# Will this change to a Trainium2 kernel pass its check?

The kernel runs 3 model parts in a row (bertb, ebf, cerebras) on the 8 cores of one Trainium2 chip. It is written with Tile and Bass and kept as a source tree under src/, which a build step joins into one file. The check builds it, runs it in the instruction-level simulator with the race detector on, and compares the outputs with a reference. The source before the change passes.

## The change

~~~diff
--- a/src/bertb/attend.py
+++ b/src/bertb/attend.py
@@ -19,7 +19,7 @@
         nc.tensor.wait_ge(att["mx"], j - 1)
     for b in range(2):
         key = 640 * half + 320 * b
-        op = nc.tensor.matmul(banks[:, b, 0:320], k.t[f"q{head}"][0:64, q : q + m], k.t[f"k{head}"][0:64, key : key + 320], start=True, stop=True)
+        op = nc.tensor.matmul(banks[:, b, 0:320], k.t[f"q{head}"][:, q : q + m], k.t[f"k{head}"][:, key : key + 320], start=True, stop=True)
     op.then_inc(att["sc"], 1)
     nc.vector.wait_ge(att["sc"], j + 1)
     nc.vector.tensor_reduce(k.t["pm"][0:m, j % 8 : j % 8 + 1], banks[:, :, 0:320], AX.XY, ALU.max).then_inc(att["mx"], 1)
@@ -109,7 +109,8 @@
     nc, s = k.nc, k.s
     nc.tensor.wait_ge(s.act, n.act)
     nc.tensor.wait_ge(s.dve, n.dve)
-    nc.tensor.wait_ge(s.pool, n.pool)
+    nc.tensor.wait_ge(s.pool, 12)
+    nc.scalar.preload_act_table_set("natural_log_exp_and_others")
     nc.scalar.wait_ge(s.pe, n.pe)
     nc.vector.wait_ge(s.pe, n.pe)
     nc.vector.memset(k.t["mixa"][:, T:], 0.0)
@@ -140,6 +141,7 @@
 def windows_of_a(k, n):
     nc, s, t = k.nc, k.s, k.t
     nc.gpsimd.wait_ge(s.att["mv"], 3)
+    nc.gpsimd.wait_ge(s.pool, n.pool)
     send = t["send"][0:64]
     nc.gpsimd.tensor_copy(send[:, :, 0:64], t["mixa"][:, 0:SEG0].rearrange("p (r q) -> p r q", r=8)).then_inc(s.pool, 1)
     segs = windows(t["mixa"], SEG0 - 4, 40).rearrange("p (g r) q -> p g r q", g=3)
--- a/src/bertb/ffn.py
+++ b/src/bertb/ffn.py
@@ -12,6 +12,7 @@
     nc, s, t = k.nc, k.s, k.t
     wo = [k.u[f"bertb_wo{h}"] for h in range(2)]
     nc.tensor.wait_ge(s.first["own"], 64)
+    nc.tensor.wait_ge(s.first["rows0"], 32)
     nc.tensor.wait_ge(s.att["mx"], 2 * 16)
     for i in ORDER:
         m = TILES[i][1]
--- a/src/bertb/load.py
+++ b/src/bertb/load.py
@@ -1,23 +1,23 @@
 from concourse import bass
 from src.bertb.config import D, SEG0, SEGS, WIN
 from src.bertb.plan import B_DOWN, B_O
-from src.common import vec
-def rows_act(k):
+def first_act(k):
     nc, s, rows = k.nc, k.s, k.t["rows0"]
+    for i, name in enumerate(("bertb_w_q", "bertb_w_k", "bertb_w_v")):
+        nc.scalar.dma_start(out=k.t["wraw"][:, i], in_=k.ins[name][:, :].rearrange("(k p) n -> p k n", p=128)).then_inc(s.first["wqkv"], 16)
     for i, name in enumerate(("bertb_b_q", "bertb_b_k", "bertb_b_v")):
         nc.scalar.dma_start(out=rows[0:1, 192 * i : 192 * i + 192], in_=bass.AP(k.ins[name], 0, [[192, 1], [1, 192]])).then_inc(s.first["row"], 16)
-    for col, name in ((B_O, "bertb_b_o"), (B_DOWN, "bertb_b_down")):
-        nc.scalar.dma_start(out=rows[0:1, col : col + D], in_=bass.AP(k.ins[name], 0, [[D, 1], [1, D]])).then_inc(s.first["row"], 16)
-    vec.load(nc, s, k.ins, k.t["vec_rows"])
-    for i, name in enumerate(("bertb_g_m", "bertb_b_m")):
-        nc.scalar.dma_start(out=k.t["gm_bm"][:, i, :], in_=bass.AP(k.ins[name], 0, [[0, 120], [1, D]])).then_inc(s.first["bcast"], 16)
 def first_sync(k):
-    nc, s, x = k.nc, k.s, k.ins["bertb_x"]
-    for i, name in enumerate(("bertb_w_q", "bertb_w_k", "bertb_w_v")):
-        nc.sync.dma_start(out=k.t["wraw"][:, i], in_=k.ins[name][:, :].rearrange("(k p) n -> p k n", p=128)).then_inc(s.first["wqkv"], 16)
-    tiles = x[:, :].rearrange("(t p) d -> p t d", p=128)
+    nc, s = k.nc, k.s
+    tiles = k.ins["bertb_x"][:, :].rearrange("(t p) d -> p t d", p=128)
     for i in range(5):
         nc.sync.dma_start(out=k.t["xs"][:, 2 * i : 2 * i + 2, :], in_=tiles[:, 2 * i : 2 * i + 2, :]).then_inc(s.first[f"x{i}"], 16)
+def rows_sync(k):
+    nc, s = k.nc, k.s
+    for col, name in ((B_O, "bertb_b_o"), (B_DOWN, "bertb_b_down")):
+        nc.sync.dma_start(out=k.t["rows0"][0:1, col : col + D], in_=bass.AP(k.ins[name], 0, [[D, 1], [1, D]])).then_inc(s.first["rows0"], 16)
+    for i, name in enumerate(("bertb_g_m", "bertb_b_m")):
+        nc.sync.dma_start(out=k.t["gm_bm"][:, i, :], in_=bass.AP(k.ins[name], 0, [[0, 120], [1, D]])).then_inc(s.first["bcast"], 16)
 def own_sync(k, pid):
     nc, s, x, own, pad = k.nc, k.s, k.ins["bertb_x"], k.t["own"], k.dram["xpad"]
     last = SEG0 + 256 * (SEGS - 1) - 4
--- a/src/bertb/output.py
+++ b/src/bertb/output.py
@@ -8,7 +8,4 @@
         for g in range(3):
             row = 512 + 256 * g + 32 * rank
             to_rank0(out[row : row + 32, :], y0[40 * g + 4 : 40 * g + 36, 1, :], "out0")
-        if rank == 0:
-            k.nc.gpsimd.wait_ge(k.s.rx["out0"], SENDS * sum(exchange.engines(r) for r in range(8)))
-        k.nc.gpsimd.wait_ge(k.s.tx, exchange.ARRIVED + SENDS * exchange.engines(rank))
 
--- a/src/bertb/plan.py
+++ b/src/bertb/plan.py
@@ -10,11 +10,11 @@
         ("xT", [128, 6, PAD], BF16, 15360),
         ("wraw", [128, 3, 6, 192], BF16, 30816),
         ("wab", [128, 3, 6, 128], BF16, 37728),
-        ("ka", [65, T], BF16, 42336),
-        ("kb", [65, T], BF16, 44896),
-        ("qa", [65, T], BF16, 47456),
+        ("ka", [128, T], BF16, 42336),
+        ("kb", [128, T], BF16, 44896),
+        ("qa", [128, T], BF16, 47456),
         ("qbn", [64, PAD], BF16, 50016),
-        ("qb", [65, 8 * HALF], BF16, 52608),
+        ("qb", [128, 8 * HALF], BF16, 52608),
         ("vab", [128, 10, 2, 128], BF16, 54080),
         ("recv", [128, 8, LOC], BF16, 59200),
         ("rows0", [1, 2496], BF16, 62144),
--- a/src/bertb/project.py
+++ b/src/bertb/project.py
@@ -3,27 +3,35 @@
 from src.bertb.plan import AB, RAW
 from src.common.types import ACT, ALU
 CHUNKS = ((0, 512), (512, 512), (1024, 256))
-SELECT = 16
+SELECT = 12
+def frames(k, n):
+    nc, s, t = k.nc, k.s, k.t
+    nc.gpsimd.wait_ge(s.pool, n.pool)
+    for name in ("qa", "ka", "kb", "qb"):
+        nc.gpsimd.memset(t[name][64:128, :], 0.0).then_inc(s.pool, 1)
+    nc.gpsimd.wait_ge(s.pool, n.pool + 4)
+    for head in range(2):
+        nc.gpsimd.memset(t["vab"][:, :, head, HEAD:], 1.0).then_inc(s.pool, 1)
+    nc.gpsimd.wait_ge(s.pool, n.pool + 6)
+    for name in ("ka", "kb"):
+        nc.gpsimd.memset(t[name][64:65, :], 1.0).then_inc(s.pool, 1)
+    return n._replace(pool=n.pool + 8)
 def select(k, n):
     nc, s, t = k.nc, k.s, k.t
     h, not_h = 0, 1
-    nc.vector.memset(t["ka"][64:65, :], 1.0).then_inc(s.dve, 1)
-    nc.vector.memset(t["kb"][64:65, :], 1.0).then_inc(s.dve, 1)
-    for head in range(2):
-        nc.vector.memset(t["vab"][:, :, head, HEAD:], 1.0).then_inc(s.dve, 1)
     raw = t["rows0"][0:1, RAW:AB].rearrange("p (i c) -> p i c", i=3)
     ab = t["rows0"][0:1, AB : AB + 384].rearrange("p (i c) -> p i c", i=3)
     par = t["par"]
     pairs = [(t["wab"][:, i], t["wraw"][:, i], 128) for i in range(3)] + [(ab, raw, 1)]
     nc.vector.wait_ge(s.dve, n.dve)
     nc.vector.wait_ge(s.first["wqkv"], 48)
-    nc.vector.wait_ge(s.first["row"], 80)
+    nc.vector.wait_ge(s.first["row"], 48)
     for out, src, p in pairs:
         nc.vector.tensor_scalar(out[:, :, 0:64], src[:, :, 0:64], par[0:p, not_h : not_h + 1], None, ALU.mult).then_inc(s.dve, 1)
     for out, src, p in pairs:
         nc.vector.tensor_copy(out[:, :, 64:128], src[:, :, 64:128]).then_inc(s.dve, 1)
     for i, (out, src, p) in enumerate(pairs):
-        nc.vector.wait_ge(s.dve, n.dve + 5 + i)
+        nc.vector.wait_ge(s.dve, n.dve + 1 + i)
         nc.vector.scalar_tensor_tensor(out[:, :, 0:64], src[:, :, 128:192], par[0:p, h : h + 1], out[:, :, 0:64], ALU.mult, ALU.add).then_inc(s.dve, 1)
     return n._replace(dve=n.dve + SELECT)
 def transposes(k, n, lo, hi):
@@ -47,7 +55,7 @@
 def groups_before(i):
     return i + 3 * (i // 4)
 def evacs(i):
-    return i // 2 + 1 + 3 * (i // 4)
+    return i // 2 + 1 + 3 * (i // 4) + (SELECT if i % 2 == 0 and i >= 4 else 0)
 def chunk(k, n, c):
     nc, s, t = k.nc, k.s, k.t
     lo, size = CHUNKS[c]
@@ -57,14 +65,14 @@
         g = 3 * c + j
         bank = 4 + g % 4
         pe = n.pe + done + g + 1
-        before = n._replace(act=n.act + done // 2 + g, dve=n.dve + done // 2 + g)
+        before = n._replace(act=n.act + done // 2 + g, dve=n.dve + SELECT + done // 2 + g)
         if j == 0:
             nc.tensor.wait_ge(s.act, before.act)
             nc.tensor.wait_ge(s.dve, before.dve)
         elif g >= 4:
             was = n.act + min(4 * ((g - 4) // 3) + 4, 10) // 2 + g - 3
             nc.tensor.wait_ge(s.act, was)
-            nc.tensor.wait_ge(s.dve, was - n.act + n.dve)
+            nc.tensor.wait_ge(s.dve, was - n.act + n.dve + SELECT)
         if j < 2:
             w = 1 - j
             ps = k.arena.bank(bank, 128, size)
@@ -94,11 +102,12 @@
             nc.scalar.copy(out[64:128], v[64:128]).then_inc(s.act, 1)
 def emit(k, n):
     k.nc.tensor.wait_ge(k.s.pool, 4)
-    k.nc.tensor.wait_ge(k.s.dve, n.dve)
     for c in range(3):
         transposes(k, n, 4 * c, min(4 * c + 4, 10))
+        if c == 0:
+            select(k, n._replace(dve=n.dve + 2))
         chunk(k, n, c)
-    return n._replace(pe=n.pe + 19, act=n.act + 14, dve=n.dve + 14)
+    return n._replace(pe=n.pe + 19, act=n.act + 14, dve=n.dve + 14 + SELECT)
 def half_of_b(k, n):
     nc, s, par = k.nc, k.s, k.t["par"]
     nc.vector.memset(k.t["qbn"][:, T:], 0.0).then_inc(s.dve, 1)
--- a/src/cerebras/output.py
+++ b/src/cerebras/output.py
@@ -1,13 +1,10 @@
 from src.cerebras.config import COLS
 from src.common import exchange
 SENDS = 2
-def send(k, n, sent):
+def send(k, n):
     k.nc.gpsimd.wait_ge(k.s.dve, n.dve)
     k.nc.gpsimd.wait_ge(k.s.act, n.act)
     for rank, to_rank0 in exchange.arms(k):
         for i in range(2):
             to_rank0(k.dram["y2"][128 * i : 128 * i + 128, COLS * rank : COLS * rank + COLS], k.t["y2"][:, i, :], "out2")
-        if rank == 0:
-            k.nc.gpsimd.wait_ge(k.s.rx["out2"], SENDS * sum(exchange.engines(r) for r in range(8)))
-        k.nc.gpsimd.wait_ge(k.s.tx, sent(rank) + SENDS * exchange.engines(rank))
 
--- a/src/cerebras/plan.py
+++ b/src/cerebras/plan.py
@@ -24,7 +24,7 @@
             ("qb_raw", [128, T], BF16, 12448),
             ("qb2", [128, 128], BF16, 12960),
             ("vc", [128, 2, T], BF16, 13216),
-            ("mask", [128, 3, T], BF16, 74048),
+            ("mask", [128, 3, T], BF16, 28320),
             ("prob2", [128, 3, T], BF16, 14240),
             ("prob2T", [128, 3, 2, 128], BF16, 15776),
             ("mix_own", [128, 384], BF16, 17312),
--- a/src/common/consts.py
+++ b/src/common/consts.py
@@ -17,8 +17,9 @@
             ("stat", [128, 32], F32, 3968),
         ],
     )
+def load_id(nc, s, t):
+    nc.sync.dma_start(out=t["pid"][:], in_=bass.AP(nc.partition_id_tensor, 0, [[0, 128], [1, 1]])).then_inc(s.first["pid"], 16)
 def emit(nc, s, n, t):
-    nc.sync.dma_start(out=t["pid"][:], in_=bass.AP(nc.partition_id_tensor, 0, [[0, 128], [1, 1]])).then_inc(s.first["pid"], 16)
     nc.vector.memset(t["vec_rows"][:], 0.0).then_inc(s.dve, 1)
     nc.vector.memset(t["ones"][:], 1.0).then_inc(s.dve, 1)
     nc.vector.memset(t["par"][:, 4:5], -0.5).then_inc(s.dve, 1)
--- a/src/common/exchange.py
+++ b/src/common/exchange.py
@@ -13,9 +13,17 @@
         mask = groups.get_dma_mask_from_physical(arm.pa.phys, phys)
         def send(out, in_, sem):
             k.nc.gpsimd.remote_dma(
-                out_ap=out, in_ap=in_, remote_sem=k.s.rx[sem], local_sem=k.s.tx, pid=to.pnc, routing_id=to.rid, dma_engine_mask=mask
+                out_ap=out, in_ap=in_, remote_sem=k.s.rx[sem], local_sem=k.s.sent, pid=to.pnc, routing_id=to.rid, dma_engine_mask=mask
             )
         yield rank, send
+def finish(k, broadcasts, sends):
+    for arm in k.nc.gpsimd.switch_core_id(n=128):
+        rank = arm.logical % N_CORE
+        if rank == 0:
+            for sem, count in sends:
+                k.nc.gpsimd.wait_ge(k.s.rx[sem], count * sum(engines(r) for r in range(N_CORE)))
+        k.nc.gpsimd.wait_ge(k.s.sent, engines(rank) * sum(count for _, count in sends))
+    k.nc.gpsimd.wait_ge(k.s.tx, ARRIVED * broadcasts)
 def engines(rank):
     return 16 if rank < 4 else 8
 
--- a/src/common/sems.py
+++ b/src/common/sems.py
@@ -10,9 +10,10 @@
     att: dict
     rx: dict
     tx: object
+    sent: object
 ATT = ("sc", "mx", "nm", "rw", "rc", "st", "ex", "av", "mv")
 RX = ("mix0", "key0", "key1", "val0", "val1", "hand", "mix2", "row2", "stat2", "sum2", "out0", "out1", "out2", "seg2")
-FIRST = ("pid", "wqkv", "x0", "x1", "x2", "x3", "x4", "vec", "row", "xpad", "own", "bcast", "pbpad", "row1", "row2", "vec2", "xs2", "ebf_bias0", "ebf_bias1")
+FIRST = ("pid", "wqkv", "x0", "x1", "x2", "x3", "x4", "vec", "row", "rows0", "xpad", "own", "bcast", "pbpad", "row1", "row2", "vec2", "xs2", "ebf_bias0", "ebf_bias1")
 def alloc(tc):
     new = tc.alloc_semaphore
     return Sems(
@@ -25,5 +26,6 @@
         att={k: new(f"att_{k}") for k in ATT},
         rx={k: new(f"rx_{k}") for k in RX},
         tx=new("tx"),
+        sent=new("sent"),
     )
 
--- a/src/common/vec.py
+++ b/src/common/vec.py
@@ -16,11 +16,11 @@
         c += n
     raise KeyError(name)
 def load(nc, s, ins, rows):
-    nc.scalar.wait_ge(s.dve, 1)
+    nc.sync.wait_ge(s.dve, 1)
     for name, n in COLUMNS:
         if name and name not in BY_CORE:
             c = column(name)
-            nc.scalar.dma_start(out=rows[c % 128 : c % 128 + n, c // 128, :], in_=bass.AP(ins[name], 0, [[128, n], [1, 128]])).then_inc(
+            nc.sync.dma_start(out=rows[c % 128 : c % 128 + n, c // 128, :], in_=bass.AP(ins[name], 0, [[128, n], [1, 128]])).then_inc(
                 s.first["vec"], 16
             )
 def transpose(nc, s, n, arena, rows, ident, vec, bank):
--- a/src/ebf/gate.py
+++ b/src/ebf/gate.py
@@ -4,13 +4,13 @@
 from src.common.vec import column
 from src.ebf.config import CH, EPS, LOC
 ORDER = tuple(range(12, 24)) + tuple(range(12))
-SUM_AT, SQ_AT = 18, 24
+SUM_AT = 18
 def up(k, n):
     nc, s, t = k.nc, k.s, k.t
     bias = cols(t["vec"], column("ebf_b_in"), 24)
     for i, h in enumerate(ORDER):
         if i == SUM_AT:
-            sum_channels(k, n, t["uT"], 4, n.act + 12)
+            sum_channels(k, n)
             center(k, n)
         w = k.u[f"ebf_in{h // 6}"]
         if h % 6 == 0:
@@ -25,15 +25,12 @@
         nc.scalar.wait_ge(s.pe, n.pe + i + 1 + (i >= SUM_AT))
         dst = t["uT"][:, h - 12, :] if h >= 12 else t["aT"][:, h, :]
         nc.scalar.activation(out=dst, in_=ps, func=ACT.Gelu_apprx_tanh, bias=bias[h]).then_inc(s.act, 1)
-    nc.tensor.wait_ge(s.dve, n.dve + 3)
-    sum_channels(k, n, t["sq"], 5, 0)
     scale(k, n)
-    return n._replace(pe=n.pe + 26, act=n.act + 24, dve=n.dve + 19, pool=n.pool + 1)
-def sum_channels(k, n, x, bank, act):
-    if act:
-        k.nc.tensor.wait_ge(k.s.act, act)
+    return n._replace(pe=n.pe + 27, act=n.act + 24, dve=n.dve + 20, pool=n.pool + 1)
+def sum_channels(k, n):
+    k.nc.tensor.wait_ge(k.s.act, n.act + 12)
     ones = k.t["ones"][:, 0:128]
-    accumulate(k.nc, k.arena.bank(bank, 128, LOC), [(ones, x[:, c, :]) for c in range(12)]).then_inc(k.s.pe, 1)
+    accumulate(k.nc, k.arena.bank(4, 128, LOC), [(ones, k.t["uT"][:, c, :]) for c in range(12)]).then_inc(k.s.pe, 1)
 def everywhere(stat):
     return stat.unsqueeze(1).broadcast_to([128, 12, LOC])
 def center(k, n):
@@ -46,17 +43,25 @@
     nc.vector.tensor_tensor(t["sq"][:], t["cT"][:], t["cT"][:], ALU.mult).then_inc(s.dve, 1)
 def scale(k, n):
     nc, s, t = k.nc, k.s, k.t
+    nc.tensor.wait_ge(s.dve, n.dve + 3)
+    var = k.arena.bank(5, LOC, 1)
+    accumulate(nc, var, [(t["sq"][:, c, :], t["ones"][:, 0:1]) for c in range(12)]).then_inc(s.pe, 1)
     nc.vector.wait_ge(s.pe, n.pe + 26)
-    nc.vector.tensor_scalar(t["mean_g"][:], k.arena.bank(5, 128, LOC), 1.0 / CH, EPS, ALU.mult, ALU.add).then_inc(s.dve, 1)
+    nc.vector.tensor_scalar(t["var_g"][:, 0:1], var, 1.0 / CH, EPS, ALU.mult, ALU.add).then_inc(s.dve, 1)
     nc.gpsimd.wait_ge(s.dve, n.dve + 4)
-    nc.gpsimd.tensor_tensor(t["rstd_g"][:], t["mean_g"][:], t["par"][:, 4:5].broadcast_to([128, LOC]), ALU.pow).then_inc(s.pool, 1)
+    nc.gpsimd.tensor_tensor(t["var_g"][:, 1:2], t["var_g"][:, 0:1], t["par"][0:LOC, 4:5], ALU.pow).then_inc(s.pool, 1)
     nc.vector.wait_ge(s.pool, n.pool + 1)
-    nc.vector.tensor_tensor(t["cT"][:], t["cT"][:], everywhere(t["rstd_g"][:]), ALU.mult).then_inc(s.dve, 1)
+    nc.vector.tensor_scalar(t["diag_g"][:], t["ident"][0:LOC, 0:LOC], t["var_g"][:, 1:2], None, ALU.mult).then_inc(s.dve, 1)
+    nc.tensor.wait_ge(s.dve, n.dve + 5)
+    rstd = k.arena.bank(4, 128, LOC)
+    accumulate(nc, rstd, [(t["ones_f"][0:LOC, :], t["diag_g"][:])]).then_inc(s.pe, 1)
+    nc.vector.wait_ge(s.pe, n.pe + 27)
+    nc.vector.tensor_tensor(t["cT"][:], t["cT"][:], everywhere(rstd), ALU.mult).then_inc(s.dve, 1)
     gain, bias = cols(t["vec"], column("ebf_g_s"), 12), cols(t["vec"], column("ebf_b_s"), 12)
-    nc.vector.wait_ge(s.dve, n.dve + 5)
+    nc.vector.wait_ge(s.dve, n.dve + 6)
     for c in range(12):
         nc.vector.tensor_scalar(t["uT"][:, c, :], t["cT"][:, c, :], gain[c], bias[c], ALU.mult, ALU.add).then_inc(s.dve, 1)
-    nc.vector.wait_ge(s.dve, n.dve + 17)
+    nc.vector.wait_ge(s.dve, n.dve + 18)
     for side, edge in ((2, slice(0, 4)), (3, slice(LOC - 4, LOC))):
         nc.vector.tensor_scalar(t["uT"][:, :, edge], t["uT"][:, :, edge], t["par"][:, side : side + 1], None, ALU.mult).then_inc(s.dve, 1)
 
--- a/src/ebf/hand.py
+++ b/src/ebf/hand.py
@@ -17,6 +17,7 @@
         op = nc.tensor.transpose(k.arena.bank16(0, 128, m, m * c), t["xhat3"][:, 128 * c : 128 * c + 128], t["ident"][0:m, 0:m])
     op.then_inc(s.pe, 1)
     nc.vector.wait_ge(s.pe, n.pe + 1)
+    nc.vector.wait_ge(s.tx, 80)
     nc.vector.tensor_copy(t["hand_own"][:].rearrange("p c q -> p (c q)"), k.arena.bank16(0, 128, 6 * m)).then_inc(s.dve, 1)
     nc.gpsimd.wait_ge(s.dve, n.dve + 4)
     exchange.gather(k, t["hand_all"][:].rearrange("p r c q -> p r (c q)"), t["hand_own"][:].rearrange("p c q -> p (c q)"), "hand", "R p f -> S p R f")
--- a/src/ebf/output.py
+++ b/src/ebf/output.py
@@ -1,13 +1,10 @@
 from src.common import exchange
 SENDS = 3
-def send(k, n, sent):
+def send(k, n):
     k.nc.gpsimd.wait_ge(k.s.dve, n.dve)
     k.nc.gpsimd.wait_ge(k.s.act, n.act)
     for rank, to_rank0 in exchange.arms(k):
         for g in range(3):
             row = 256 * g + 32 * rank
             to_rank0(k.dram["y1"][row : row + 32, :], k.t["y1"][32 * g : 32 * g + 32, :], "out1")
-        if rank == 0:
-            k.nc.gpsimd.wait_ge(k.s.rx["out1"], SENDS * sum(exchange.engines(r) for r in range(8)))
-        k.nc.gpsimd.wait_ge(k.s.tx, sent(rank) + SENDS * exchange.engines(rank))
 
--- a/src/ebf/plan.py
+++ b/src/ebf/plan.py
@@ -9,7 +9,7 @@
 PE_VALUES = PE_KEYS + 6
 PE_QUERIES = PE_VALUES + 2
 PE_GATE = PE_QUERIES + 6
-PE_CONV = PE_GATE + 26
+PE_CONV = PE_GATE + 27
 PE_GATE_OUT = PE_CONV + 3
 PE_ATTEND = PE_GATE_OUT + 6
 PE_PROJECT = PE_ATTEND + 2
@@ -34,10 +34,12 @@
             ("cT", [128, 12, LOC], BF16, 15392),
             ("sq", [128, 12, LOC], BF16, 18272),
             ("mean_g", [128, LOC], F32, 21152),
-            ("rstd_g", [128, LOC], F32, 21632),
+            ("var_g", [LOC, 2], F32, 21632),
+            ("diag_g", [LOC, LOC], F32, 27840),
             ("gated", [128, 12, MID], BF16, 22112),
             ("pairT", [128, 12, MID], BF16, 24576),
-            ("mT", [128, 12, OWN], BF16, 27040),
+            ("mT", [128, 12, OWN], BF16, 15392),
+            ("ones_f", [128, 128], F32, 27328),
             ("prob", [128, 2, D], BF16, 29344),
             ("probT", [128, 2, 6, 128], BF16, 32416),
             ("key_all", [128, 8, 6, OWN], BF16, 35648),
@@ -48,15 +50,15 @@
             ("key_own", [128, 6, OWN], BF16, 58496),
             ("value_own", [OWN, D], BF16, 59648),
             ("qT", [128, 6, LOC], BF16, 61184),
-            ("x2", [OWN, D], BF16, 62624),
-            ("xhat2", [OWN, D], BF16, 64160),
-            ("h2T", [128, 6, OWN], BF16, 65696),
-            ("hid1T", [128, 12, OWN], BF16, 66848),
-            ("y1", [OWN, D], BF16, 69152),
-            ("hand_all", [128, 8, 6, 32], BF16, 70688),
-            ("max_sum", [LOC, 24], F32, 73760),
-            ("sel", [LOC, OWN], BF16, 73856),
-            ("ha_own", [128, 6, OWN], BF16, 66848),
+            ("x2", [OWN, D], BF16, 62720),
+            ("xhat2", [OWN, D], BF16, 64256),
+            ("h2T", [128, 6, OWN], BF16, 65792),
+            ("hid1T", [128, 12, OWN], BF16, 66944),
+            ("y1", [OWN, D], BF16, 61184),
+            ("hand_all", [128, 8, 6, 32], BF16, 69248),
+            ("max_sum", [LOC, 24], F32, 27232),
+            ("sel", [LOC, OWN], BF16, 27040),
+            ("ha_own", [128, 6, OWN], BF16, 66944),
             ("xhat3", [32, D], BF16, 54080),
             ("hand_own", [128, 6, 32], BF16, 58496),
         ],
--- a/src/ebf/project.py
+++ b/src/ebf/project.py
@@ -43,6 +43,7 @@
     return n._replace(pe=n.pe + 2, dve=n.dve + 2, act=n.act + 1)
 def send(k, n):
     nc, s, t = k.nc, k.s, k.t
+    nc.gpsimd.wait_ge(s.tx, 16)
     for i in range(2):
         nc.gpsimd.wait_ge(s.dve, n.dve - 3 + i)
         nc.gpsimd.wait_ge(s.act, n.act - 3 + 2 * i)
--- a/src/ebf/taps.py
+++ b/src/ebf/taps.py
@@ -3,6 +3,7 @@
 from src.ebf.config import LOC, own
 def gate(k, n):
     k.nc.gpsimd.wait_ge(k.s.dve, n.dve)
+    k.nc.gpsimd.wait_ge(k.s.pool, n.pool)
     diagonals(k, "dg7", column("ebf_taps"), 7)
     return n._replace(pool=n.pool + 12)
 def merge(k, n):
@@ -12,8 +13,9 @@
     diagonals(k, "dg3", column("ebf_merge_taps"), 3)
     return n._replace(pool=n.pool + 13)
 def select(k, n):
+    k.nc.gpsimd.memset(k.t["ones_f"][:], 1.0).then_inc(k.s.pool, 1)
     k.nc.gpsimd.tensor_copy(k.t["sel"][:].rearrange("p (g q) -> p g q", g=3), own(k.t["ident"][0:LOC, 0:LOC])).then_inc(k.s.pool, 1)
-    return n._replace(pool=n.pool + 1)
+    return n._replace(pool=n.pool + 2)
 def diagonals(k, out, first, taps):
     t, shape = k.t, [128, taps, 128]
     for c in range(12):
--- a/src/schedule.py
+++ b/src/schedule.py
@@ -36,15 +36,17 @@
 def bertb(k, pid):
     nc, s, t = k.nc, k.s, k.t
     n = Counts()
+    consts.load_id(nc, s, t)
+    load.first_act(k)
     load.first_sync(k)
     n = consts.emit(nc, s, n, t)
-    load.rows_act(k)
+    load.rows_sync(k)
     load.own_sync(k, pid)
-    nc.sync.wait_ge(s.dve, 1)
+    vec.load(nc, s, k.ins, t["vec_rows"])
     cer_load.columns(k, pid)
     ebf_load.position_bias(k)
     stream.load(nc, s, [u for u in k.u.values() if u.after <= bertb_plan.PE_OUT])
-    n = project.select(k, n)
+    n = project.frames(k, n)
     n = project.emit(k, n)
     n = project.half_of_b(k, n)
     n = vec.transpose(nc, s, n, k.arena, t["vec_rows"], t["ident"], t["vec"], 0)
@@ -64,14 +66,14 @@
     ffn.up(k, n)
     n = ffn.down(k, before_up)
     n = ffn.norm_m(k, n)
-    output.send(k, n)
+    n = taps.select(k, n)
     return n
 def ebf(k, n, pid):
     n = norm_in.emit(k, n)
-    n = taps.select(k, n)
     n = ebf_project.keys(k, n)
     n = ebf_project.values(k, n)
     ebf_project.send(k, n)
+    output.send(k, n)
     n = ebf_project.queries(k, n)
     n = gate.up(k, n)
     n = conv.taps(k, n)
@@ -86,11 +88,11 @@
     before_up = n
     mlp.up(k, n)
     n = mlp.down(k, before_up)
-    sent = lambda rank: exchange.ARRIVED * 5 + output.SENDS * exchange.engines(rank)
-    ebf_output.send(k, n, sent)
+    n = hand.emit(k, n)
+    ebf_output.send(k, n)
+    return n
+def cerebras(k, n, pid):
     n = cer_load.masks(k, n)
-    return hand.emit(k, n)
-def cerebras(k, n, pid):
     cer_load.residual(k, pid)
     n = cer_project.gains(k, n)
     n = cer_project.emit(k, n)
@@ -100,8 +102,8 @@
     n = cer_mlp.up(k, n)
     n = cer_mlp.down(k, n)
     n = cer_mlp.total(k, n)
-    sent = lambda rank: exchange.ARRIVED * 11 + (output.SENDS + ebf_output.SENDS) * exchange.engines(rank)
-    cer_output.send(k, n, sent)
+    cer_output.send(k, n)
+    exchange.finish(k, 11, (("out0", output.SENDS), ("out1", ebf_output.SENDS), ("out2", cer_output.SENDS)))
 def store(tc, outs, dram):
     nc = tc.nc
     with tc.If(nc.partition_id() == 0):
~~~

## Review

The diff moves memory in src/ebf/plan.py and src/cerebras/plan.py, widens ka, kb, qa and qb to 128 partitions at unchanged offsets in src/bertb/plan.py, moves loads between queues, and splits tx into tx and sent. This look at src/ebf/plan.py asks where the moved tensor mT lies and which tensors share those bytes.

~~~text
$ cat -n src/ebf/plan.py | sed -n '1,80p'
1	from concourse import bass
2	from src.bertb import plan as before
3	from src.common import arena as A
4	from src.common.stream import Unit, by_chunks
5	from src.common.types import BF16, F32
6	from src.ebf.config import D, LOC, MID, OWN
7	PE_NORM = before.PE_END
8	PE_KEYS = PE_NORM + 2
9	PE_VALUES = PE_KEYS + 6
10	PE_QUERIES = PE_VALUES + 2
11	PE_GATE = PE_QUERIES + 6
12	PE_CONV = PE_GATE + 26
13	PE_GATE_OUT = PE_CONV + 3
14	PE_ATTEND = PE_GATE_OUT + 6
15	PE_PROJECT = PE_ATTEND + 2
16	PE_MERGE = PE_PROJECT + 8
17	PE_NORM_M = PE_MERGE + 4
18	PE_UP = PE_NORM_M + 2
19	PE_DOWN = PE_UP + 12
20	PE_HAND = PE_DOWN + 1
21	PE_END = PE_HAND + 1
22	B_V, B_MERGE, B_DOWN = 0, 768, 1536
23	PB = 1552
24	def tensors(arena):
25	    diagonals = A.table(arena, A.DIAG, A.WORK, [("dg7", [128, 12, 7, 128], BF16, 0), ("dg3", [128, 12, 3, 128], BF16, 21504)])
26	    return diagonals | A.table(
27	        arena, A.WORK, A.END,
28	        [
29	            ("rows1", [1, 2304], BF16, 0),
30	            ("mixn", [128, D], BF16, 4608),
31	            ("mixT1", [128, 6, LOC], BF16, 6144),
32	            ("aT", [128, 12, LOC], BF16, 9632),
33	            ("uT", [128, 12, LOC], BF16, 12512),
34	            ("cT", [128, 12, LOC], BF16, 15392),
35	            ("sq", [128, 12, LOC], BF16, 18272),
36	            ("mean_g", [128, LOC], F32, 21152),
37	            ("rstd_g", [128, LOC], F32, 21632),
38	            ("gated", [128, 12, MID], BF16, 22112),
39	            ("pairT", [128, 12, MID], BF16, 24576),
40	            ("mT", [128, 12, OWN], BF16, 27040),
41	            ("prob", [128, 2, D], BF16, 29344),
42	            ("probT", [128, 2, 6, 128], BF16, 32416),
43	            ("key_all", [128, 8, 6, OWN], BF16, 35648),
44	            ("value_all", [128, 6, D], BF16, 44864),
45	            ("xhat", [LOC, D], BF16, 54080),
46	            ("haT", [128, 6, LOC], BF16, 55616),
47	            ("hgT", [128, 6, LOC], BF16, 57056),
48	            ("key_own", [128, 6, OWN], BF16, 58496),
49	            ("value_own", [OWN, D], BF16, 59648),
50	            ("qT", [128, 6, LOC], BF16, 61184),
51	            ("x2", [OWN, D], BF16, 62624),
52	            ("xhat2", [OWN, D], BF16, 64160),
53	            ("h2T", [128, 6, OWN], BF16, 65696),
54	            ("hid1T", [128, 12, OWN], BF16, 66848),
55	            ("y1", [OWN, D], BF16, 69152),
56	            ("hand_all", [128, 8, 6, 32], BF16, 70688),
57	            ("max_sum", [LOC, 24], F32, 73760),
58	            ("sel", [LOC, OWN], BF16, 73856),
59	            ("ha_own", [128, 6, OWN], BF16, 66848),
60	            ("xhat3", [32, D], BF16, 54080),
61	            ("hand_own", [128, 6, 32], BF16, 58496),
62	        ],
63	    )
64	def units(ins, pbpad, pid):
65	    w = lambda name, c0, c1: ins[f"ebf_w_{name}"][:, c0:c1].rearrange("(k p) n -> p k n", p=128)
66	    rows = lambda name, r0, r1: ins[f"ebf_w_{name}"][r0:r1, :].rearrange("(k p) n -> p k n", p=128)
67	    out = [
68	        Unit("ebf_k", [128, 6, D], by_chunks(w("k", 0, D), 3), PE_VALUES),
69	        Unit("ebf_v", [128, 6, D], by_chunks(w("v", 0, D), 3), PE_QUERIES),
70	        Unit("ebf_q", [128, 6, D], by_chunks(w("q", 0, D), 3), PE_GATE),
71	    ]
72	    for b, done in ((2, 6), (3, 12), (0, 18), (1, 25)):
73	        out.append(Unit(f"ebf_in{b}", [128, 6, D], by_chunks(w("in", D * b, D * b + D), 3), PE_GATE + done))
74	    for b in range(2):
75	        out.append(Unit(f"ebf_out{b}", [128, 6, D], by_chunks(rows("out", D * b, D * b + D), 3), PE_ATTEND))
76	    for b in range(2):
77	        window = lambda q: bass.AP(pbpad, pid * -32 + (736 - 256 * (2 - q) + 6 * b * PB), [[1, 40], [PB, 6], [1, D]])
78	        parts = [(slice(40 * q, 40 * q + 40), window(q)) for q in range(3)]
79	        out.append(Unit(f"ebf_bias{b}", [LOC, 6, D], parts[0:2], PE_ATTEND + b + 1, parts[2]))
80	    out.append(Unit("ebf_o", [128, 6, D], by_chunks(w("o", 0, D), 3), PE_MERGE))
~~~

This look at src/schedule.py asks what stands between conv and the end of the kernel, masks and hand and the output sends included.

~~~text
$ cat -n src/schedule.py | sed -n '78,110p'
78	    k.nc.sync.wait_ge(k.s.dve, n.dve)
79	    cer_load.rows(k, pid)
80	    stream.load(k.nc, k.s, [u for u in k.u.values() if u.after > ebf_plan.PE_CONV])
81	    n = conv.project(k, n)
82	    n = ebf_attend.emit(k, n)
83	    n = merge.project(k, n)
84	    n = merge.emit(k, n)
85	    n = mlp.norm_m(k, n)
86	    before_up = n
87	    mlp.up(k, n)
88	    n = mlp.down(k, before_up)
89	    sent = lambda rank: exchange.ARRIVED * 5 + output.SENDS * exchange.engines(rank)
90	    ebf_output.send(k, n, sent)
91	    n = cer_load.masks(k, n)
92	    return hand.emit(k, n)
93	def cerebras(k, n, pid):
94	    cer_load.residual(k, pid)
95	    n = cer_project.gains(k, n)
96	    n = cer_project.emit(k, n)
97	    n = cer_attend.emit(k, n)
98	    n = cer_out.emit(k, n)
99	    n = cer_mlp.norm_m(k, n)
100	    n = cer_mlp.up(k, n)
101	    n = cer_mlp.down(k, n)
102	    n = cer_mlp.total(k, n)
103	    sent = lambda rank: exchange.ARRIVED * 11 + (output.SENDS + ebf_output.SENDS) * exchange.engines(rank)
104	    cer_output.send(k, n, sent)
105	def store(tc, outs, dram):
106	    nc = tc.nc
107	    with tc.If(nc.partition_id() == 0):
108	        nc.sync.dma_start(out=outs[0][:, :], in_=dram["y0"][:, :])
109	        nc.sync.dma_start(out=outs[1][:, :], in_=dram["y1"][:, :])
110	        nc.sync.dma_start(out=outs[2][:, :], in_=dram["y2"][:, :])
~~~

This look at src/common/exchange.py asks which increments tx receives in gather, scatter and the output sends, before the split into tx and sent.

~~~text
$ cat -n src/common/exchange.py | sed -n '1,20p'
1	from concourse import replica_groups as groups
2	N_CORE = 8
3	ARRIVED = 16
4	def scatter(k, out, in_, sem, pattern):
5	    k.nc.gpsimd.remote_dma_broadcast_einops(out, in_, remote_sem=k.s.rx[sem], local_sem=k.s.tx, rearrange=pattern)
6	def gather(k, out, in_, sem, pattern, **sizes):
7	    k.nc.gpsimd.remote_dma_broadcast_einops(out, in_, remote_sem=k.s.rx[sem], local_sem=k.s.tx, repeat=pattern, sizes=sizes or None)
8	def arms(k):
9	    for arm in k.nc.gpsimd.switch_core_id(n=128):
10	        rank = arm.logical % N_CORE
11	        phys = groups.logical_to_physical_core_id(arm.logical - rank)
12	        to = type(arm.pa).from_phys(phys)
13	        mask = groups.get_dma_mask_from_physical(arm.pa.phys, phys)
14	        def send(out, in_, sem):
15	            k.nc.gpsimd.remote_dma(
16	                out_ap=out, in_ap=in_, remote_sem=k.s.rx[sem], local_sem=k.s.tx, pid=to.pnc, routing_id=to.rid, dma_engine_mask=mask
17	            )
18	        yield rank, send
19	def engines(rank):
20	    return 16 if rank < 4 else 8
~~~

Hazards now open: hand_own against key_own; mT against cT; row 64 of qa read by the widened product. What in src/bertb/attend.py writes row 64 and orders it?

~~~text
$ cat -n src/bertb/attend.py | sed -n '1,78p'
1	from src.bertb.config import SEG0, T
2	from src.bertb.project import windows
3	from src.common.types import ACT, ALU, AX
4	CHUNKS = (("a", 0, 256), ("a", 256, 512), ("a", 768, 512), ("b", 256, 480), ("b", 0, 256))
5	N_KEY = T // 128
6	N_UNIT = sum(-(-q // 128) for _, _, q in CHUNKS)
7	RING = 4
8	def units(c):
9	    _, q0, nq = CHUNKS[c]
10	    return [(q0 + u, min(128, nq - u)) for u in range(0, nq, 128)]
11	def unit0(c):
12	    return sum(len(units(i)) for i in range(c))
13	def score(k, c, u, half):
14	    nc, att = k.nc, k.s.att
15	    head, (q, m) = CHUNKS[c][0], units(c)[u]
16	    j = 2 * (unit0(c) + u) + half
17	    banks = k.arena.bank(2 * (j % 2), m, 1024).rearrange("p (b x) -> p b x", b=2)
18	    if j >= 2:
19	        nc.tensor.wait_ge(att["mx"], j - 1)
20	    for b in range(2):
21	        key = 640 * half + 320 * b
22	        op = nc.tensor.matmul(banks[:, b, 0:320], k.t[f"q{head}"][0:64, q : q + m], k.t[f"k{head}"][0:64, key : key + 320], start=True, stop=True)
23	    op.then_inc(att["sc"], 1)
24	    nc.vector.wait_ge(att["sc"], j + 1)
25	    nc.vector.tensor_reduce(k.t["pm"][0:m, j % 8 : j % 8 + 1], banks[:, :, 0:320], AX.XY, ALU.max).then_inc(att["mx"], 1)
26	def negate(k, c, u):
27	    nc, att = k.nc, k.s.att
28	    m, g = units(c)[u][1], unit0(c) + u
29	    nc.vector.wait_ge(att["mx"], 2 * g + 2)
30	    if g >= 4:
31	        nc.vector.wait_ge(att["rw"], g - 3)
32	    nc.vector.tensor_reduce(k.t["nm"][0:m, g % 4 : g % 4 + 1], k.t["pm"][0:m, 2 * g % 8 : 2 * g % 8 + 2], AX.X, ALU.max, negate=True).then_inc(att["nm"], 1)
33	def turn(k, c, u):
34	    nc, att = k.nc, k.s.att
35	    m, g = units(c)[u][1], unit0(c) + u
36	    nc.tensor.wait_ge(att["nm"], g + 1)
37	    if u == 0:
38	        nc.tensor.wait_ge(att["rc"], c)
39	    row = k.arena.bank(6, 1, m, 128 * u, row0=64)
40	    nc.tensor.matmul(row, k.t["nm"][0:m, g % 4 : g % 4 + 1], k.t["ident"][0:m, 0:m], start=True, stop=True).then_inc(att["rw"], 1)
41	def row_copy(k, c):
42	    head, q0, nq = CHUNKS[c]
43	    k.nc.scalar.wait_ge(k.s.att["rw"], unit0(c + 1))
44	    k.nc.scalar.copy(k.t[f"q{head}"][64:65, q0 : q0 + nq], k.arena.bank(6, 1, nq, row0=64)).then_inc(k.s.att["rc"], 1)
45	def turned(k, c, i):
46	    nc, att = k.nc, k.s.att
47	    head, q0, nq = CHUNKS[c]
48	    e = N_KEY * c + i
49	    if i == 0:
50	        nc.tensor.wait_ge(att["rc"], c + 1)
51	    if e >= 2:
52	        nc.tensor.wait_ge(att["ex"], e - 1)
53	    nc.tensor.matmul(
54	        k.arena.bank(4 + e % 2, 128, nq), k.t[f"k{head}"][:, 128 * i : 128 * i + 128], k.t[f"q{head}"][:, q0 : q0 + nq], start=True, stop=True
55	    ).then_inc(att["st"], 1)
56	def exponential(k, c, i):
57	    nc, att = k.nc, k.s.att
58	    nq, e = CHUNKS[c][2], N_KEY * c + i
59	    nc.scalar.wait_ge(att["st"], e + 1)
60	    if e >= RING:
61	        nc.scalar.wait_ge(att["av"], e - RING + 1)
62	    nc.scalar.activation(out=k.t["pt"][:, e % RING, 0:nq], in_=k.arena.bank(4 + e % 2, 128, nq), func=ACT.Exp).then_inc(att["ex"], 1)
63	def product(k, c, i):
64	    nc, att = k.nc, k.s.att
65	    head, _, nq = CHUNKS[c]
66	    e = N_KEY * c + i
67	    nc.tensor.wait_ge(att["ex"], e + 1)
68	    if i == 0:
69	        nc.tensor.wait_ge(att["mv"], c)
70	    nc.tensor.matmul(
71	        k.arena.bank(7, 128, nq), k.t["vab"][:, i, "ab".index(head), :], k.t["pt"][:, e % RING, 0:nq], start=i == 0, stop=i == N_KEY - 1
72	    ).then_inc(att["av"], 1)
73	def inverse(k, n, c):
74	    nc, s, att, t = k.nc, k.s, k.s.att, k.t
75	    nq = CHUNKS[c][2]
76	    nc.scalar.wait_ge(att["av"], N_KEY * (c + 1))
77	    if c:
78	        nc.scalar.wait_ge(att["mv"], c)
~~~

src/bertb/attend.py lines 43 to 44 show row_copy filling row 64 after all turns of its chunk, so score reads zeros there. The diff shows just the added line in send of src/ebf/project.py. This look asks what keys, values, send and queries write, and what each engine waits for.

~~~text
$ cat -n src/ebf/project.py | sed -n '1,69p'
1	from src.common import exchange, stream
2	from src.common.mm import accumulate, cols, pair
3	from src.common.types import ACT, ALU
4	from src.common.vec import column
5	from src.ebf.config import D, LOC, OWN, own
6	from src.ebf.plan import B_V
7	def keys(k, n):
8	    nc, s, t = k.nc, k.s, k.t
9	    w = k.u["ebf_k"]
10	    stream.arrived(nc.tensor, s, w)
11	    nc.tensor.wait_ge(s.dve, n.dve - 3)
12	    nc.tensor.wait_ge(s.act, n.act - 3)
13	    bias = cols(t["vec"], column("ebf_b_k"), 6)
14	    for m in range(6):
15	        if m >= 2:
16	            nc.tensor.wait_ge(s.act if m % 2 else s.dve, (n.act if m % 2 else n.dve) + m // 2)
17	        ps = k.arena.bank(2 + m % 2, 128, LOC)
18	        accumulate(nc, ps, [(w.tensor[:, c, 128 * m : 128 * m + 128], t["haT"][:, c, :]) for c in range(6)]).then_inc(s.pe, 1)
19	        dst = t["key_own"][:, m, :].rearrange("p (g q) -> p g q", g=3)
20	        if m % 2:
21	            nc.scalar.wait_ge(s.pe, n.pe + m + 1)
22	            nc.scalar.activation(out=dst, in_=own(ps), func=ACT.Identity, bias=bias[m]).then_inc(s.act, 1)
23	        else:
24	            nc.vector.wait_ge(s.pe, n.pe + m + 1)
25	            nc.vector.tensor_scalar(dst, own(ps), bias[m], None, ALU.add).then_inc(s.dve, 1)
26	    return n._replace(pe=n.pe + 6, dve=n.dve + 3, act=n.act + 3)
27	def values(k, n):
28	    nc, s, t = k.nc, k.s, k.t
29	    w = k.u["ebf_v"]
30	    stream.arrived(nc.tensor, s, w)
31	    nc.tensor.wait_ge(s.first["row1"], 48)
32	    nc.vector.tensor_copy(t["ha_own"][:].rearrange("p c (g q) -> p c g q", g=3), t["haT"][:].rearrange("p c (g q) -> p c g q", g=3)[:, :, :, 4:36]).then_inc(s.dve, 1)
33	    nc.tensor.wait_ge(s.dve, n.dve + 1)
34	    for b in range(2):
35	        ps = pair(k.arena, 4, OWN)[:, b]
36	        part = slice(384 * b, 384 * b + 384)
37	        accumulate(nc, ps, [(t["ones"][0:1, 0:OWN], t["rows1"][0:1, B_V + 384 * b : B_V + 384 * b + 384])], stop=False)
38	        accumulate(nc, ps, [(t["ha_own"][:, c, :], w.tensor[:, c, part]) for c in range(6)], start=False).then_inc(s.pe, 1)
39	    nc.vector.wait_ge(s.pe, n.pe + 1)
40	    nc.vector.tensor_copy(t["value_own"][:, 0:384], pair(k.arena, 4, OWN)[:, 0]).then_inc(s.dve, 1)
41	    nc.scalar.wait_ge(s.pe, n.pe + 2)
42	    nc.scalar.copy(t["value_own"][:, 384:], pair(k.arena, 4, OWN)[:, 1]).then_inc(s.act, 1)
43	    return n._replace(pe=n.pe + 2, dve=n.dve + 2, act=n.act + 1)
44	def send(k, n):
45	    nc, s, t = k.nc, k.s, k.t
46	    for i in range(2):
47	        nc.gpsimd.wait_ge(s.dve, n.dve - 3 + i)
48	        nc.gpsimd.wait_ge(s.act, n.act - 3 + 2 * i)
49	        part = slice(3 * i, 3 * i + 3)
50	        to, mine = t["key_all"][:, :, part].rearrange("p r m q -> p r (m q)"), t["key_own"][:, part].rearrange("p m q -> p (m q)")
51	        exchange.gather(k, to, mine, f"key{i}", "R p f -> S p R f")
52	    nc.gpsimd.wait_ge(s.dve, n.dve)
53	    nc.gpsimd.wait_ge(s.act, n.act)
54	    for i in range(2):
55	        part = slice(384 * i, 384 * i + 384)
56	        exchange.gather(k, t["value_all"][:, :, part], t["value_own"][:, part], f"val{i}", "R (g i) f -> S (R i) g f", g=6)
57	def queries(k, n):
58	    nc, s, t = k.nc, k.s, k.t
59	    w = k.u["ebf_q"]
60	    stream.arrived(nc.tensor, s, w)
61	    bias = cols(t["vec"], column("ebf_b_q"), 6)
62	    for m in range(6):
63	        if m >= 2:
64	            nc.tensor.wait_ge(s.dve, n.dve + m - 1)
65	        ps = k.arena.bank(6 + m % 2, 128, LOC)
66	        accumulate(nc, ps, [(w.tensor[:, c, 128 * m : 128 * m + 128], t["haT"][:, c, :]) for c in range(6)]).then_inc(s.pe, 1)
67	        nc.vector.wait_ge(s.pe, n.pe + m + 1)
68	        nc.vector.tensor_scalar(t["qT"][:, m, :], ps, bias[m], 0.125, ALU.add, ALU.mult).then_inc(s.dve, 1)
69	    return n._replace(pe=n.pe + 6, dve=n.dve + 6)
~~~

The plan moves mT onto cT bytes, 15392. This look at src/ebf/merge.py asks who writes and reads mT and what orders those against the last read of cT.

~~~text
$ cat -n src/ebf/merge.py | sed -n '1,71p'
1	from src.common import stream
2	from src.common.mm import accumulate, cols, pair
3	from src.common.types import ACT, ALU
4	from src.common.vec import column
5	from src.ebf.config import LOC, MID, OWN, near
6	from src.ebf.plan import B_MERGE
7	def project(k, n):
8	    nc, s, t = k.nc, k.s, k.t
9	    w = k.u["ebf_o"]
10	    bias = cols(t["vec"], column("ebf_b_o"), 6)
11	    nc.tensor.wait_ge(s.dve, n.dve)
12	    for c in range(6):
13	        op = nc.tensor.transpose(k.arena.bank16(c // 3, 128, LOC, LOC * (c % 3)), t["mixn"][0:LOC, 128 * c : 128 * c + 128], t["ident"][0:LOC, 0:LOC])
14	        if c % 3 == 2:
15	            op.then_inc(s.pe, 1)
16	    flat = lambda b: t["mixT1"][:, 3 * b : 3 * b + 3, :].rearrange("p c q -> p (c q)")
17	    nc.vector.wait_ge(s.pe, n.pe + 1)
18	    nc.vector.tensor_copy(flat(0), k.arena.bank16(0, 128, 3 * LOC)).then_inc(s.dve, 1)
19	    nc.scalar.wait_ge(s.pe, n.pe + 2)
20	    nc.scalar.copy(flat(1), k.arena.bank16(1, 128, 3 * LOC)).then_inc(s.act, 1)
21	    stream.arrived(nc.tensor, s, w)
22	    nc.tensor.wait_ge(s.dve, n.dve + 1)
23	    nc.tensor.wait_ge(s.act, n.act + 1)
24	    for m in range(6):
25	        if m >= 4:
26	            nc.tensor.wait_ge(s.act if m % 2 else s.dve, (n.act if m % 2 else n.dve) + m // 2)
27	        ps = k.arena.bank(2 + m % 4, 128, MID)
28	        accumulate(nc, ps, [(w.tensor[:, c, 128 * m : 128 * m + 128], near(t["mixT1"][:, c, :])) for c in range(6)]).then_inc(s.pe, 1)
29	        dst = t["pairT"][:, m, :]
30	        if m % 2:
31	            nc.scalar.wait_ge(s.pe, n.pe + 2 + m + 1)
32	            nc.scalar.activation(out=dst, in_=ps, func=ACT.Identity, bias=bias[m]).then_inc(s.act, 1)
33	        else:
34	            nc.vector.wait_ge(s.pe, n.pe + 2 + m + 1)
35	            nc.vector.tensor_scalar(dst, ps, bias[m], None, ALU.add).then_inc(s.dve, 1)
36	    nc.vector.wait_ge(s.dve, n.dve + 4)
37	    nc.vector.wait_ge(s.act, n.act + 4)
38	    for side, edge in ((2, slice(0, 1)), (3, slice(MID - 1, MID))):
39	        nc.vector.tensor_scalar(t["pairT"][:, :, edge], t["pairT"][:, :, edge], t["par"][:, side : side + 1], None, ALU.mult).then_inc(s.dve, 1)
40	    return n._replace(pe=n.pe + 8, dve=n.dve + 6, act=n.act + 4)
41	def emit(k, n):
42	    nc, s, t = k.nc, k.s, k.t
43	    nc.tensor.wait_ge(s.dve, n.dve)
44	    nc.tensor.wait_ge(s.act, n.act)
45	    for b in range(2):
46	        ps = pair(k.arena, 4, OWN)[:, b]
47	        part = slice(384 * b, 384 * b + 384)
48	        accumulate(nc, ps, [(t["sel"][:], t["y0"][0:LOC, 1, part])], stop=False)
49	        accumulate(nc, ps, [(t["ones"][0:1, 0:OWN], t["rows1"][0:1, B_MERGE + 384 * b : B_MERGE + 384 * b + 384])], start=False, stop=False)
50	    for g in range(3):
51	        for c in range(4 * g, 4 * g + 4):
52	            x = t["pairT"][:, c, :].rearrange("p (g q) -> p g q", g=3)
53	            op = accumulate(nc, k.arena.bank(g, 128, OWN, OWN * (c % 4)), [(t["dg3"][:, c, j, :], x[:, :, j : j + 32]) for j in range(3)])
54	        op.then_inc(s.pe, 1)
55	        out = t["mT"][:, 4 * g : 4 * g + 4, :].rearrange("p c q -> p (c q)")
56	        if g % 2:
57	            nc.scalar.wait_ge(s.pe, n.pe + g + 1)
58	            nc.scalar.copy(out, k.arena.bank(g, 128, 4 * OWN)).then_inc(s.act, 1)
59	        else:
60	            nc.vector.wait_ge(s.pe, n.pe + g + 1)
61	            nc.vector.tensor_copy(out, k.arena.bank(g, 128, 4 * OWN)).then_inc(s.dve, 1)
62	    for i in range(2):
63	        stream.arrived(nc.tensor, s, k.u[f"ebf_merge{i}"])
64	    for c in range(12):
65	        if c % 4 == 0:
66	            nc.tensor.wait_ge(s.act if c == 4 else s.dve, n.act + 1 if c == 4 else n.dve + 1 + c // 8)
67	        w = k.u[f"ebf_merge{c // 6}"].tensor[:, c % 6]
68	        for b in range(2):
69	            op = accumulate(nc, pair(k.arena, 4, OWN)[:, b], [(t["mT"][:, c, :], w[:, 384 * b : 384 * b + 384])], start=False, stop=c == 11)
70	    op.then_inc(s.pe, 1)
71	    return n._replace(pe=n.pe + 4, dve=n.dve + 2, act=n.act + 1)
~~~

The diff adds a wait on tx 80 by the vector engine before hand_own is written. This look at src/ebf/hand.py asks which counts and waits hand.emit uses now that it follows mlp.down directly.

~~~text
$ cat -n src/ebf/hand.py | sed -n '1,23p'
1	from src.common import exchange, norm
2	from src.common.mm import halves
3	from src.ebf.config import EPS
4	def emit(k, n):
5	    nc, s, t = k.nc, k.s, k.t
6	    m, x = 32, t["y1"][0:32, :]
7	    nc.gpsimd.wait_ge(s.dve, n.dve)
8	    nc.gpsimd.wait_ge(s.act, n.act)
9	    exchange.gather(k, k.dram["y1_all"][:, :], x, "seg2", "R p f -> S (R p) f")
10	    nc.vector.wait_ge(s.dve, n.dve)
11	    nc.vector.wait_ge(s.act, n.act)
12	    norm.stats(nc, s, n.dve, n.pool, halves(x), t["stat"], m, 0, EPS, t["par"])
13	    nc.scalar.wait_ge(s.pool, n.pool + 3)
14	    norm.normalize(nc, s, t["xhat3"][:], x, t["stat"], m, 0)
15	    nc.tensor.wait_ge(s.act, n.act + 1)
16	    for c in range(6):
17	        op = nc.tensor.transpose(k.arena.bank16(0, 128, m, m * c), t["xhat3"][:, 128 * c : 128 * c + 128], t["ident"][0:m, 0:m])
18	    op.then_inc(s.pe, 1)
19	    nc.vector.wait_ge(s.pe, n.pe + 1)
20	    nc.vector.tensor_copy(t["hand_own"][:].rearrange("p c q -> p (c q)"), k.arena.bank16(0, 128, 6 * m)).then_inc(s.dve, 1)
21	    nc.gpsimd.wait_ge(s.dve, n.dve + 4)
22	    exchange.gather(k, t["hand_all"][:].rearrange("p r c q -> p r (c q)"), t["hand_own"][:].rearrange("p c q -> p (c q)"), "hand", "R p f -> S p R f")
23	    return n._replace(dve=n.dve + 4, pool=n.pool + 3, act=n.act + 1, pe=n.pe + 1)
~~~

This look at src/common/consts.py asks how many pool counts emit adds, so that the fixed waits 4 and 12 on pool can be checked.

~~~text
$ cat -n src/common/consts.py | sed -n '1,42p'
1	from concourse import bass
2	from src.common import arena as A
3	from src.common.types import ALU, BF16, F32, U32
4	def tensors(arena):
5	    return A.table(
6	        arena, A.CONST, A.DIAG,
7	        [
8	            ("ident", [128, 128], BF16, 0),
9	            ("flip", [128, 120], BF16, 256),
10	            ("ones", [128, 512], BF16, 512),
11	            ("vec", [128, 384], F32, 1536),
12	            ("vec_rows", [128, 3, 128], BF16, 3072),
13	            ("par", [128, 8], F32, 3840),
14	            ("pid", [128, 1], U32, 3872),
15	            ("pid_f", [128, 1], F32, 3904),
16	            ("bit", [128, 1], U32, 3936),
17	            ("stat", [128, 32], F32, 3968),
18	        ],
19	    )
20	def emit(nc, s, n, t):
21	    nc.sync.dma_start(out=t["pid"][:], in_=bass.AP(nc.partition_id_tensor, 0, [[0, 128], [1, 1]])).then_inc(s.first["pid"], 16)
22	    nc.vector.memset(t["vec_rows"][:], 0.0).then_inc(s.dve, 1)
23	    nc.vector.memset(t["ones"][:], 1.0).then_inc(s.dve, 1)
24	    nc.vector.memset(t["par"][:, 4:5], -0.5).then_inc(s.dve, 1)
25	    nc.gpsimd.memset(t["ident"][:], 0.0).then_inc(s.pool, 1)
26	    nc.gpsimd.memset(t["flip"][:], 0.0).then_inc(s.pool, 1)
27	    nc.gpsimd.wait_ge(s.pool, n.pool + 2)
28	    for name, base, step, width in (("ident", 0, -1, 128), ("flip", -119, 1, 120)):
29	        nc.gpsimd.affine_select(
30	            out=t[name][:], in_=t[name][:], compare_op=ALU.not_equal, fill=1.0, base=base, pattern=[[step, width]], channel_multiplier=1
31	        ).then_inc(s.pool, 1)
32	    par, pid_f = t["par"], t["pid_f"]
33	    nc.vector.wait_ge(s.first["pid"], 16)
34	    nc.vector.tensor_copy(pid_f[:], t["pid"][:]).then_inc(s.dve, 1)
35	    nc.vector.tensor_scalar(t["bit"][:], t["pid"][:], 1, None, ALU.bitwise_and).then_inc(s.dve, 1)
36	    nc.vector.wait_ge(s.dve, n.dve + 5)
37	    nc.vector.tensor_scalar(par[:, 2:3], pid_f[:], 0.5, None, ALU.is_gt).then_inc(s.dve, 1)
38	    nc.vector.tensor_scalar(par[:, 3:4], pid_f[:], 6.5, None, ALU.is_lt).then_inc(s.dve, 1)
39	    nc.vector.tensor_copy(par[:, 0:1], t["bit"][:]).then_inc(s.dve, 1)
40	    nc.vector.wait_ge(s.dve, n.dve + 8)
41	    nc.vector.tensor_scalar(par[:, 1:2], par[:, 0:1], -1.0, 1.0, ALU.mult, ALU.add).then_inc(s.dve, 1)
42	    return n._replace(pool=n.pool + 4, dve=n.dve + 9)
~~~

src/ebf/hand.py lines 7 to 9 send seg2, on gpsimd, before the new vector wait on tx 80, and exchange.gather gives that send local_sem tx too, so six broadcasts can feed a wait for five. Where in lib/concourse does the race detector treat a wait that several DMA increments can satisfy?

~~~text
$ grep -rnE '[Ss]emaphore.{0,40}[Rr]ac(e|y)|[Rr]ace.{0,40}[Ss]em|class .*Race|preload_act_table_set|natural_log_exp_and_others' lib/concourse
(library or docs, not printed)
~~~

The grep in lib pointed to lib/concourse/race_detector.pyi, class SemaphoreRace at line 42 and class RaceDetector at line 112. This grep in src asks for the complete list of lines that use tx, gather, scatter or cT, so that the count 80 and the reads of cT before mT can be checked.

~~~text
$ grep -rnE '\.tx\b|exchange\.(gather|scatter)|rstd_g|"cT"|"mT"|"hand_own"|"key_own"|"row_all"|"mask"' src
src/ebf/output.py:12:        k.nc.gpsimd.wait_ge(k.s.tx, sent(rank) + SENDS * exchange.engines(rank))
src/ebf/hand.py:9:    exchange.gather(k, k.dram["y1_all"][:, :], x, "seg2", "R p f -> S (R p) f")
src/ebf/hand.py:20:    nc.vector.tensor_copy(t["hand_own"][:].rearrange("p c q -> p (c q)"), k.arena.bank16(0, 128, 6 * m)).then_inc(s.dve, 1)
src/ebf/hand.py:22:    exchange.gather(k, t["hand_all"][:].rearrange("p r c q -> p r (c q)"), t["hand_own"][:].rearrange("p c q -> p (c q)"), "hand", "R p f -> S p R f")
src/ebf/project.py:19:        dst = t["key_own"][:, m, :].rearrange("p (g q) -> p g q", g=3)
src/ebf/project.py:50:        to, mine = t["key_all"][:, :, part].rearrange("p r m q -> p r (m q)"), t["key_own"][:, part].rearrange("p m q -> p (m q)")
src/ebf/project.py:51:        exchange.gather(k, to, mine, f"key{i}", "R p f -> S p R f")
src/ebf/project.py:56:        exchange.gather(k, t["value_all"][:, :, part], t["value_own"][:, part], f"val{i}", "R (g i) f -> S (R i) g f", g=6)
src/ebf/merge.py:55:        out = t["mT"][:, 4 * g : 4 * g + 4, :].rearrange("p c q -> p (c q)")
src/ebf/merge.py:69:            op = accumulate(nc, pair(k.arena, 4, OWN)[:, b], [(t["mT"][:, c, :], w[:, 384 * b : 384 * b + 384])], start=False, stop=c == 11)
src/ebf/gate.py:44:    nc.vector.tensor_tensor(t["cT"][:], t["uT"][:], everywhere(t["mean_g"][:]), ALU.subtract).then_inc(s.dve, 1)
src/ebf/gate.py:46:    nc.vector.tensor_tensor(t["sq"][:], t["cT"][:], t["cT"][:], ALU.mult).then_inc(s.dve, 1)
src/ebf/gate.py:52:    nc.gpsimd.tensor_tensor(t["rstd_g"][:], t["mean_g"][:], t["par"][:, 4:5].broadcast_to([128, LOC]), ALU.pow).then_inc(s.pool, 1)
src/ebf/gate.py:54:    nc.vector.tensor_tensor(t["cT"][:], t["cT"][:], everywhere(t["rstd_g"][:]), ALU.mult).then_inc(s.dve, 1)
src/ebf/gate.py:58:        nc.vector.tensor_scalar(t["uT"][:, c, :], t["cT"][:, c, :], gain[c], bias[c], ALU.mult, ALU.add).then_inc(s.dve, 1)
src/ebf/plan.py:34:            ("cT", [128, 12, LOC], BF16, 15392),
src/ebf/plan.py:37:            ("rstd_g", [128, LOC], F32, 21632),
src/ebf/plan.py:40:            ("mT", [128, 12, OWN], BF16, 27040),
src/ebf/plan.py:48:            ("key_own", [128, 6, OWN], BF16, 58496),
src/ebf/plan.py:61:            ("hand_own", [128, 6, 32], BF16, 58496),
src/schedule.py:56:    exchange.scatter(k, t["recv"][:], t["send"][:].rearrange("p r q -> p (r q)"), "mix0", "R p (S f) -> S p R f")
src/common/exchange.py:5:    k.nc.gpsimd.remote_dma_broadcast_einops(out, in_, remote_sem=k.s.rx[sem], local_sem=k.s.tx, rearrange=pattern)
src/common/exchange.py:7:    k.nc.gpsimd.remote_dma_broadcast_einops(out, in_, remote_sem=k.s.rx[sem], local_sem=k.s.tx, repeat=pattern, sizes=sizes or None)
src/common/exchange.py:16:                out_ap=out, in_ap=in_, remote_sem=k.s.rx[sem], local_sem=k.s.tx, pid=to.pnc, routing_id=to.rid, dma_engine_mask=mask
src/cerebras/output.py:12:        k.nc.gpsimd.wait_ge(k.s.tx, sent(rank) + SENDS * exchange.engines(rank))
src/cerebras/mlp.py:21:        nc.vector.tensor_scalar(rows, t["row_all"][:, :, i, :], col(norm.MEAN), col(norm.RSTD), ALU.subtract, ALU.mult).then_inc(s.dve, 1)
src/cerebras/mlp.py:75:    exchange.scatter(k, t["sum_all"][:].rearrange("p r (i c) -> p r i c", i=2), t["part"][:], "sum2", "R p i (S c) -> S p R i c")
src/cerebras/plan.py:27:            ("mask", [128, 3, T], BF16, 74048),
src/cerebras/plan.py:36:            ("row_all", [128, 8, 2, COLS], BF16, 25856),
src/cerebras/attend.py:13:        accumulate(nc, k.arena.bank(u, 128, T), [(t["ident"][:], t["mask"][:, u, :]), (q, t["kc"][:, a, :])]).then_inc(s.pe, 1)
src/cerebras/attend.py:37:    exchange.gather(k, t["mix_all"][:], t["mix_own"][:], "mix2", "R p f -> S p R f")
src/cerebras/load.py:19:    nc, s, mask, par = k.nc, k.s, k.t["mask"], k.t["par"]
src/cerebras/out.py:24:    exchange.gather(k, t["stat_all"][:].rearrange("p r i c -> p r (i c)"), t["stat_own"][:].rearrange("p i c -> p (i c)"), "stat2", "R p f -> S p R f")
src/cerebras/out.py:26:    exchange.gather(k, t["row_all"][:].rearrange("p r i c -> p r (i c)"), t["row_own"][:].rearrange("p i c -> p (i c)"), "row2", "R p f -> S p R f")
src/bertb/output.py:13:        k.nc.gpsimd.wait_ge(k.s.tx, exchange.ARRIVED + SENDS * exchange.engines(rank))
~~~

The src grep showed 11 broadcasts on tx, with mix0, key0, key1, val0, val1 and seg2, in schedule, project and hand, ahead of the wait. Which page says what happens when more DMA increments are in flight than a wait needs?

~~~text
$ grep -rnE 'SemaphoreRace|(increments?|DMAs?|transfers?|sends?)[^|]{0,80}(out of order|any order|either order|in flight)[^|]{0,120}(wait|semaphore|count)|wait[^|]{0,60}(ambiguous|partial|intermediate|total|full count)' docs/trainium-docs
(library or docs, not printed)
~~~

The grep pointed to docs/trainium-docs/engines/05-dma-engines.md line 152: where two DMAs share one semaphore while both are in flight, a wait meant for the earlier one can be satisfied although part of its data is still missing. What do the lines around it add on the detector?

~~~text
$ cat -n docs/trainium-docs/engines/05-dma-engines.md | sed -n '136,175p'
(library or docs, not printed)
~~~

The lines around 152 of 05-dma-engines.md say that, of two DMAs in flight on the same semaphore, the later one's early engine completions can satisfy a wait meant for the earlier one, and they advise a semaphore for each slot in flight; they do not name the detector. The open question for the run is whether the detector reports the wait on tx 80 in src/ebf/hand.py, and under which class.

## Verdict

1. The change takes output sends off tx and adds a vector wait, tx 80, before hand_own (58496) overwrites key_own (58496), source of key0 and key1. Before, ebf_output.send waited for the full tx total before hand.emit.
2. Now mix0, key0, key1, val0 and val1 can give 5*16 = 80, but hand.py line 9 sends seg2 on tx first, and lines 12 to 20 order the wait behind it. Six broadcasts, 96 in all, can feed a wait for 80: seg2's increments can stand in for a key send's. This risk weighs most; likely a semaphore race.
3. Score products: attend.py lines 36 to 44 write row 64 of a chunk after its scores, and CHUNKS are disjoint per head; frames zero the rest, pool 12 = 4+8. Closed.
4. mT on cT: merge.py 43 waits on all vector counts, and cT is used only in gate.py. Closed.

Forecast: semaphore race.

## The check

~~~text
tile_stack_bertb_ebf_cerebras.py: 41 modules, 1861 lines
E   concourse.bass_interp.WorkerRaceCondition: Worker process crashed during simulation: 1 (exit code 1), 2 (exit code 1), 3 (exit code 1), 4 (exit code 1), 5 (exit code 1), 6 (exit code 1), 7 (exit code 1), 8 (exit code 1)
E   Worker 1 raised bass_rust.SemaphoreRace: DVE (I-3936) waits for semaphore $156 tx >= 80, which can be met by Pool (I-2006) (incremented it to 32), Pool (I-2009) (incremented it to 48), Pool (I-2012) (incremented it to 64), Pool (I-2013) (incremented it to 80) and also by Pool (I-2009) (incremented it to 48), Pool (I-2012) (incremented it to 64), Pool (I-2013) (incremented it to 80), Pool (I-3912) (incremented it to 96): on hardware the wait may pass after either.
E   (The other workers' errors are in this exception's `raised`, and on stderr.)
1 failed
~~~

## Finding the cause

The check raised SemaphoreRace: the vector engine's wait for tx 80 can be met with Pool I-2006 at 32 or without it and with I-3912 at 96. How does the changed src/ebf/hand.py place that wait against the seg2 gather and the gpsimd work?

~~~text
$ cat -n src/ebf/hand.py | sed -n '1,24p'
1	from src.common import exchange, norm
2	from src.common.mm import halves
3	from src.ebf.config import EPS
4	def emit(k, n):
5	    nc, s, t = k.nc, k.s, k.t
6	    m, x = 32, t["y1"][0:32, :]
7	    nc.gpsimd.wait_ge(s.dve, n.dve)
8	    nc.gpsimd.wait_ge(s.act, n.act)
9	    exchange.gather(k, k.dram["y1_all"][:, :], x, "seg2", "R p f -> S (R p) f")
10	    nc.vector.wait_ge(s.dve, n.dve)
11	    nc.vector.wait_ge(s.act, n.act)
12	    norm.stats(nc, s, n.dve, n.pool, halves(x), t["stat"], m, 0, EPS, t["par"])
13	    nc.scalar.wait_ge(s.pool, n.pool + 3)
14	    norm.normalize(nc, s, t["xhat3"][:], x, t["stat"], m, 0)
15	    nc.tensor.wait_ge(s.act, n.act + 1)
16	    for c in range(6):
17	        op = nc.tensor.transpose(k.arena.bank16(0, 128, m, m * c), t["xhat3"][:, 128 * c : 128 * c + 128], t["ident"][0:m, 0:m])
18	    op.then_inc(s.pe, 1)
19	    nc.vector.wait_ge(s.pe, n.pe + 1)
20	    nc.vector.wait_ge(s.tx, 80)
21	    nc.vector.tensor_copy(t["hand_own"][:].rearrange("p c q -> p (c q)"), k.arena.bank16(0, 128, 6 * m)).then_inc(s.dve, 1)
22	    nc.gpsimd.wait_ge(s.dve, n.dve + 4)
23	    exchange.gather(k, t["hand_all"][:].rearrange("p r c q -> p r (c q)"), t["hand_own"][:].rearrange("p c q -> p (c q)"), "hand", "R p f -> S p R f")
24	    return n._replace(dve=n.dve + 4, pool=n.pool + 3, act=n.act + 1, pe=n.pe + 1)
~~~

Line 20 of src/ebf/hand.py holds the wait behind seg2 on line 9, and the vector copy on line 21 follows gpsimd work through pool, act and pe. Does taking the wait on gpsimd ahead of line 9, when five broadcasts are issued, clear the race?

SemaphoreRace: DVE I-3936 waits for tx 80. In src/ebf/hand.py that is line 20, added by the change to keep hand_own off the bytes of key_own while the key sends still read them. mix0, key0, key1, val0 and val1 raise tx by 16 each, 80 in all, but line 9 has already sent seg2 (likely Pool I-3912), which raises it to 96. The change took the output sends' full-total wait on tx off gpsimd ahead of seg2, so the seg2 increments can replace those of an earlier send (the message's second list leaves out I-2006), and 80 no longer proves that all five have finished.

~~~diff
--- a/src/ebf/hand.py
+++ b/src/ebf/hand.py
@@ -6,6 +6,7 @@
     m, x = 32, t["y1"][0:32, :]
     nc.gpsimd.wait_ge(s.dve, n.dve)
     nc.gpsimd.wait_ge(s.act, n.act)
+    nc.gpsimd.wait_ge(s.tx, 80)
     exchange.gather(k, k.dram["y1_all"][:, :], x, "seg2", "R p f -> S (R p) f")
     nc.vector.wait_ge(s.dve, n.dve)
     nc.vector.wait_ge(s.act, n.act)
@@ -17,7 +18,6 @@
         op = nc.tensor.transpose(k.arena.bank16(0, 128, m, m * c), t["xhat3"][:, 128 * c : 128 * c + 128], t["ident"][0:m, 0:m])
     op.then_inc(s.pe, 1)
     nc.vector.wait_ge(s.pe, n.pe + 1)
-    nc.vector.wait_ge(s.tx, 80)
     nc.vector.tensor_copy(t["hand_own"][:].rearrange("p c q -> p (c q)"), k.arena.bank16(0, 128, 6 * m)).then_inc(s.dve, 1)
     nc.gpsimd.wait_ge(s.dve, n.dve + 4)
     exchange.gather(k, t["hand_all"][:].rearrange("p r c q -> p r (c q)"), t["hand_own"][:].rearrange("p c q -> p (c q)"), "hand", "R p f -> S p R f")
~~~

The check likely passes: gpsimd waits for 80 while five broadcasts can have raised tx, and the copy into hand_own follows through pool, act and pe. A second fault, hidden so far behind this race, is possible but less likely.

~~~text
tile_stack_bertb_ebf_cerebras.py: 41 modules, 1861 lines
Relative error of output 0 in the simulator: 3.541e-03
Relative error of output 1 in the simulator: 5.658e-03
Relative error of output 2 in the simulator: 6.309e-03
1 passed
~~~

The fix was run again with one part left out at a time (lines of the changed kernel):
- src/ebf/hand.py:9: needed; without it: E   concourse.bass_interp.WorkerRaceCondition: Worker process crashed during simulation: 1 (exit code 1), 2 (exit code 1), 3 (exit code 1), 4 (exit code 1), 5 (exit code 1), 6 (exit code 1), 7 (exit c
- src/ebf/hand.py:20: not needed, the check passes without it.

What is left of the fix, which passes:

~~~diff
--- a/src/ebf/hand.py
+++ b/src/ebf/hand.py
@@ -6,6 +6,7 @@
     m, x = 32, t["y1"][0:32, :]
     nc.gpsimd.wait_ge(s.dve, n.dve)
     nc.gpsimd.wait_ge(s.act, n.act)
+    nc.gpsimd.wait_ge(s.tx, 80)
     exchange.gather(k, k.dram["y1_all"][:, :], x, "seg2", "R p f -> S (R p) f")
     nc.vector.wait_ge(s.dve, n.dve)
     nc.vector.wait_ge(s.act, n.act)
~~~

## Why

The change took the output sends off tx, and with them the gpsimd wait for tx's total that ebf_output.send made ahead of hand.emit. Instead, the vector engine waited for tx 80 at src/ebf/hand.py line 20, before hand_own overwrites key_own's bytes at 58496. Mix0, key0, key1, val0 and val1 add 16 each, 80 in all, but line 9 sends seg2 on tx first. The run raised SemaphoreRace: tx >= 80 could be met with Pool I-2006, or without it and with I-3912, likely seg2. Adding only a gpsimd wait for 80 before seg2, with the vector wait kept, passed.

In these runs, the vector wait for 80 failed when no such gpsimd wait preceded seg2; what held, before the change and after the fix, was gpsimd waiting for tx's total so far before sending seg2.

Read before the verdict: src/ebf/plan.py:1-80, src/schedule.py:78-110, src/common/exchange.py:1-20, src/bertb/attend.py:1-78, src/ebf/project.py:1-69, src/ebf/merge.py:1-71, src/ebf/hand.py:1-23, src/common/consts.py:1-42, docs/trainium-docs/engines/05-dma-engines.md:136-175.
